# Will this change to a Trainium2 kernel pass its check?

The kernel runs 3 model parts in a row (qwen306, citri, f5) on the 8 cores of one Trainium2 chip. It is written with Tile and Bass and kept as a source tree under src/, which a build step joins into one file. The check builds it, runs it in the instruction-level simulator with the race detector on, and compares the outputs with a reference. The source before the change passes.

## The change

~~~diff
--- a/src/qwen306/attn.py
+++ b/src/qwen306/attn.py
@@ -14,11 +14,13 @@
     top = stat[:, N_MAX + h : N_MAX + h + 1]
     softmax.row_max(nc, top, ps[:, :end])
     nc.vector.tensor_scalar(k.sb("q.diag", j % 2)[:, h, :], k.consts.ident[:], top, None, ALU.mult)
+def next_bank(k):
+    k.turn_st += 1
+    return B_ST[k.turn_st % len(B_ST)]
 def weigh(k, j, g):
     nc, qkt, pt = k.nc, k.sb("q.qkt"), k.sb("q.pt", j % 2)
     n = min(2, j + 1 - g)
-    ps = k.bank(B_ST[(k.turn_st) % len(B_ST)], [P, n, HEADS, P], F32, "st")
-    k.turn_st += 1
+    ps = k.bank(next_bank(k), [P, n, HEADS, P], F32, "st")
     for i in range(n):
         key = g + i
         nc.tensor.matmul(ps[:, i], lhsT=qkt[:, 2, key * P : (key + 1) * P], rhs=qkt[:, 0:2, j * P : (j + 1) * P], start=True, stop=False)
--- a/src/qwen306/boot.py
+++ b/src/qwen306/boot.py
@@ -12,11 +12,12 @@
     for n, _, _ in WEIGHTS:
         w = k.sb(f"q.w{n}")
         burst(k, f"w{n}", [(w, w[:], k.ins[f"qwen306_w_{n}"][:, :].rearrange("(p k) c -> p k c", k=KT))])
+def load_gains(k):
+    rows = k.sb("q.rows")
+    burst(k, "gains", [(rows, rows[:, at : at + size], k.ins[f"qwen306_{n}"][:].unsqueeze(0)) for n, at, size in GAINS], k.nc.scalar)
 def load_tables(k):
-    raw, rows = k.sb("q.raw"), k.sb("q.rows")
-    moves = [(rows, rows[:, at : at + size], k.ins[f"qwen306_{n}"][:].unsqueeze(0)) for n, at, size in GAINS]
-    moves += [(raw, raw[:, i, :, :], k.ins[f"qwen306_{n}"][:, :].rearrange("(p r) c -> p r c", p=P)) for i, n in enumerate(("cos", "sin"))]
-    burst(k, "tables", moves)
+    raw = k.sb("q.raw")
+    burst(k, "tables", [(raw, raw[:, i, :, :], k.ins[f"qwen306_{n}"][:, :].rearrange("(p r) c -> p r c", p=P)) for i, n in enumerate(("cos", "sin"))])
 def load_own(k, pid):
     nc, x, own = k.nc, k.ins["qwen306_x"], k.sb("q.own")
     nc.sync.dma_start(own[:LEN_B, :], x[bass.ds(pid * LEN_B + FIRST_B, LEN_B), :])
--- a/src/qwen306/pipeline.py
+++ b/src/qwen306/pipeline.py
@@ -2,49 +2,53 @@
 from src.common.types import ENG
 from src.qwen306 import attn, boot, proj, qkv
 from src.qwen306.config import B_EARLY, B_GRAM, B_QKV, B_TURN, B_XT, HEADS, TILES
-AHEAD = 4
+AHEAD = 3
 def prologue(k):
     warm.hold(k, B_TURN, 6)
+    qkv.turn_x(k, 0, B_XT[0])
+    qkv.row_scale(k, 0, B_GRAM)
+    warm.hold(k, B_TURN, 8)
+    boot.spread_gains(k)
+    boot.fold_gain(k)
+    qkv.scale_rows(k, 0, qkv.project(k, 0, B_EARLY[0]))
+    qkv.turn_x(k, 1, B_XT[1])
+    qkv.row_scale(k, 1, B_GRAM)
+    boot.turn_rows(k)
+    ps = qkv.project(k, 1, B_EARLY[2])
+    boot.turn_columns(k)
+    qkv.scale_rows(k, 1, ps)
+    qkv.turn_x(k, 2, B_XT[2])
+    qkv.row_scale(k, 2, B_GRAM)
+    qkv.turn_x(k, 3, B_XT[0])
+    qkv.scale_rows(k, 2, qkv.project(k, 2, B_EARLY[0]))
+    qkv.row_scale(k, 3, B_GRAM)
+    qkv.turn_x(k, 4, B_XT[1])
     for j in range(2):
-        qkv.turn_x(k, j, B_XT[j])
-        qkv.row_scale(k, j, B_GRAM)
-    boot.spread_gains(k)
-    boot.turn_rows(k)
-    boot.fold_gain(k)
-    for j in range(AHEAD):
-        ps = qkv.project(k, j, B_EARLY[0])
-        if j == 0:
-            boot.turn_columns(k)
-        qkv.scale_rows(k, j, ps)
-        qkv.turn_x(k, j + 2, B_XT[j % 3])
-        if j + 2 <= AHEAD:
-            qkv.row_scale(k, j + 2, B_GRAM)
-        if j >= 2:
-            qkv.rope(k, j - 2)
-            qkv.turn_qk(k, j - 2)
+        qkv.rope(k, j)
+        qkv.turn_qk(k, j)
     for h in range(HEADS):
         attn.scores(k, 0, h)
 def step(k, j):
-    ahead = j + 1 < TILES
-    if ahead:
+    groups = list(range(0, j + 1, 2))
+    if j + 1 < TILES:
         attn.scores(k, j + 1, 0)
-    if j + 2 < TILES:
-        qkv.rope(k, j + 2)
-    groups = list(range(0, j + 1, 2))
     for g in groups[:2]:
         attn.weigh(k, j, g)
-    if ahead:
+    if j + 1 < TILES:
         attn.scores(k, j + 1, 1)
     for g in groups[2:]:
         attn.weigh(k, j, g)
+    if j:
+        attn.turn_mix(k, j - 1)
+    ps = qkv.project(k, j + AHEAD, B_QKV) if j + AHEAD < TILES else None
     if j + 2 < TILES:
+        qkv.rope(k, j + 2)
         qkv.turn_qk(k, j + 2)
+    if ps:
+        qkv.scale_rows(k, j + AHEAD, ps)
     attn.mix(k, j)
-    if j + AHEAD < TILES:
-        qkv.scale_rows(k, j + AHEAD, qkv.project(k, j + AHEAD, B_QKV))
-    attn.turn_mix(k, j)
     if j + AHEAD + 1 < TILES:
-        qkv.row_scale(k, j + AHEAD + 1, B_QKV)
+        qkv.row_scale(k, j + AHEAD + 1, attn.next_bank(k))
     if j + AHEAD + 2 < TILES:
         qkv.turn_x(k, j + AHEAD + 2, B_TURN)
 def run(k):
--- a/src/schedule.py
+++ b/src/schedule.py
@@ -62,10 +62,11 @@
     with k.tc.manual_schedule(engines={ENG.SP, ENG.Pool, ENG.DVE}):
         warm.start(k)
         k.consts = consts.Consts(k)
+        q_boot.load_gains(k)
         q_boot.load_x(k, range(1))
+        q_boot.load_weights(k)
+        q_boot.load_x(k, range(1, 2))
         q_boot.load_tables(k)
-        q_boot.load_x(k, range(1, 2))
-        q_boot.load_weights(k)
         q_boot.load_x(k, range(2, q_config.TILES))
         for j in range(q_config.TILES):
             k.nc.gpsimd.memset(k.sb("q.qkv", j)[:, 512:513], 1.0)
~~~

## Review

The diff reorders prologue and step in src/qwen306/pipeline.py and lowers AHEAD from 4 to 3. This look reads the whole of that file: what does run do after the last step, and which calls there depend on the order that the hunk changes?

~~~text
$ cat -n src/qwen306/pipeline.py | sed -n '1,75p'
1	from src.common import warm
2	from src.common.types import ENG
3	from src.qwen306 import attn, boot, proj, qkv
4	from src.qwen306.config import B_EARLY, B_GRAM, B_QKV, B_TURN, B_XT, HEADS, TILES
5	AHEAD = 4
6	def prologue(k):
7	    warm.hold(k, B_TURN, 6)
8	    for j in range(2):
9	        qkv.turn_x(k, j, B_XT[j])
10	        qkv.row_scale(k, j, B_GRAM)
11	    boot.spread_gains(k)
12	    boot.turn_rows(k)
13	    boot.fold_gain(k)
14	    for j in range(AHEAD):
15	        ps = qkv.project(k, j, B_EARLY[0])
16	        if j == 0:
17	            boot.turn_columns(k)
18	        qkv.scale_rows(k, j, ps)
19	        qkv.turn_x(k, j + 2, B_XT[j % 3])
20	        if j + 2 <= AHEAD:
21	            qkv.row_scale(k, j + 2, B_GRAM)
22	        if j >= 2:
23	            qkv.rope(k, j - 2)
24	            qkv.turn_qk(k, j - 2)
25	    for h in range(HEADS):
26	        attn.scores(k, 0, h)
27	def step(k, j):
28	    ahead = j + 1 < TILES
29	    if ahead:
30	        attn.scores(k, j + 1, 0)
31	    if j + 2 < TILES:
32	        qkv.rope(k, j + 2)
33	    groups = list(range(0, j + 1, 2))
34	    for g in groups[:2]:
35	        attn.weigh(k, j, g)
36	    if ahead:
37	        attn.scores(k, j + 1, 1)
38	    for g in groups[2:]:
39	        attn.weigh(k, j, g)
40	    if j + 2 < TILES:
41	        qkv.turn_qk(k, j + 2)
42	    attn.mix(k, j)
43	    if j + AHEAD < TILES:
44	        qkv.scale_rows(k, j + AHEAD, qkv.project(k, j + AHEAD, B_QKV))
45	    attn.turn_mix(k, j)
46	    if j + AHEAD + 1 < TILES:
47	        qkv.row_scale(k, j + AHEAD + 1, B_QKV)
48	    if j + AHEAD + 2 < TILES:
49	        qkv.turn_x(k, j + AHEAD + 2, B_TURN)
50	def run(k):
51	    k.turn_st = 0
52	    with k.tc.manual_schedule(engines={ENG.PE, ENG.Activation, ENG.DVE, ENG.Pool}):
53	        prologue(k)
54	    x = proj.open_exchange(k)
55	    with k.tc.manual_schedule(engines={ENG.PE, ENG.Activation, ENG.DVE}):
56	        for j in range(TILES):
57	            step(k, j)
58	            if j == 2:
59	                proj.send_early(k, x)
60	    proj.send_late(k, x)
61	    warm.hold(k, B_QKV, 14)
62	    x.close()
~~~

Run calls send_early after step 2 and send_late after the loop, and the changed step j turns only mix j-1. From lines 54-60 this look follows proj: which turned mix tiles do send_early and send_late read, and does proj turn the last one?

~~~text
$ cat -n src/qwen306/proj.py | sed -n '1,70p'
1	from src.common.exchange import Exchange
2	from src.common.matmul import accumulate, flip
3	from src.common.norms import inv_sqrt, mean_square
4	from src.common.types import ALU, F32, P
5	from src.qwen306.config import B_H2, B_PROJ, EPS, FIRST_B, KT, LEN_B, WIDTH
6	WORD = "R p h (S t) -> S p (R h) t"
7	def open_exchange(k):
8	    every = k.sb("q.mixall")
9	    return Exchange(k, "mix", [every[:, :, LEN_B:], every[:, :, :LEN_B]])
10	def send_early(k, x):
11	    x.send(k.sb("q.mix")[:, :, :FIRST_B], scatter=WORD)
12	def send_late(k, x):
13	    x.send(k.sb("q.mix")[:, :, FIRST_B:], scatter=WORD)
14	def project(k):
15	    nc, every, x1 = k.nc, k.sb("q.mixall"), k.sb("q.x1")
16	    ps = k.bank(B_PROJ, [P, WIDTH], F32, "wo")
17	    for n in range(2):
18	        col = slice(512 * n, 512 * n + 512)
19	        accumulate(nc, ps[:, col], [(every[:, c, :], k.stream.take(f"q.wo{c // 4}")[:, c % 4, col]) for c in range(16)])
20	        nc.vector.tensor_tensor(x1[:, col], ps[:, col], k.sb("q.own")[:, col], ALU.add)
21	    for i in range(4):
22	        k.stream.done(f"q.wo{i}")
23	def norm(k):
24	    nc, x1, h2, stat = k.nc, k.sb("q.x1"), k.sb("q.h2"), k.sb("q.stat2")
25	    mean_square(nc, stat[:, 0:1], x1[:], WIDTH, k.sb("q.waste")[:])
26	    inv_sqrt(k, stat[:, 1:2], stat[:, 0:1], EPS)
27	    nc.vector.tensor_scalar(h2[:], x1[:], stat[:, 1:2], None, ALU.mult)
28	    ps = flip(k, B_H2, [h2[:, i * P : (i + 1) * P] for i in range(KT)], P, "h2t")
29	    for i in range(KT):
30	        nc.vector.tensor_scalar(k.sb("q.h2t")[:, i, :], ps[:, i, :], k.vec.col("qwen306_g_m", i), None, ALU.mult)
~~~

The diff moves the calls of attn.turn_mix and attn.mix in step, and adds next_bank in src/qwen306/attn.py, which attn.weigh now calls. This look reads that file: which tiles and banks does each of these functions write and read, and where do they rotate?

~~~text
$ cat -n src/qwen306/attn.py | sed -n '1,75p'
1	from src.common import softmax
2	from src.common.types import ACT, ALU, F32, P
3	from src.qwen306.config import B_PV, B_S, B_ST, B_TURN, HEAD, HEADS
4	N_MAX, N_INV = 8, 10
5	def scores(k, j, h):
6	    nc, qkt, stat, end = k.nc, k.sb("q.qkt"), k.sb("q.stat", j), (j + 1) * P
7	    one = end <= 512
8	    ps = k.bank(B_S + h if one else B_S, [P, 512 if one else 1024], F32, "s")
9	    query = qkt[:, h, j * P : end]
10	    for c in range(0, end, 512):
11	        e = min(end, c + 512)
12	        nc.tensor.matmul(ps[:, c:e], lhsT=query, rhs=qkt[:, 2, c:e], start=True, stop=e < end)
13	    nc.tensor.matmul(ps[:, j * P : end], lhsT=k.consts.ident[:], rhs=k.consts.causal[:], start=False, stop=True)
14	    top = stat[:, N_MAX + h : N_MAX + h + 1]
15	    softmax.row_max(nc, top, ps[:, :end])
16	    nc.vector.tensor_scalar(k.sb("q.diag", j % 2)[:, h, :], k.consts.ident[:], top, None, ALU.mult)
17	def weigh(k, j, g):
18	    nc, qkt, pt = k.nc, k.sb("q.qkt"), k.sb("q.pt", j % 2)
19	    n = min(2, j + 1 - g)
20	    ps = k.bank(B_ST[(k.turn_st) % len(B_ST)], [P, n, HEADS, P], F32, "st")
21	    k.turn_st += 1
22	    for i in range(n):
23	        key = g + i
24	        nc.tensor.matmul(ps[:, i], lhsT=qkt[:, 2, key * P : (key + 1) * P], rhs=qkt[:, 0:2, j * P : (j + 1) * P], start=True, stop=False)
25	        if key == j:
26	            nc.tensor.matmul(ps[:, i], lhsT=k.consts.ident[:], rhs=k.consts.causal_t[:], start=False, stop=False)
27	        nc.tensor.matmul(ps[:, i], lhsT=k.consts.ones[:], rhs=k.sb("q.diag", j % 2)[:], start=False, stop=True)
28	    nc.scalar.activation(pt[:, g : g + n], ps[:], ACT.Exp)
29	def mix(k, j):
30	    nc, pt, stat, out = k.nc, k.sb("q.pt", j % 2), k.sb("q.stat", j), k.sb("q.mixrow", j % 2)
31	    ps = k.bank(B_PV, [P, HEADS, HEAD + 1], F32, "pv")
32	    for h in range(HEADS):
33	        for i in range(j + 1):
34	            nc.tensor.matmul(ps[:, h, :], lhsT=pt[:, i, h, :], rhs=k.sb("q.qkv", i)[:, 384:513], start=i == 0, stop=i == j)
35	    inv = stat[:, N_INV : N_INV + HEADS]
36	    nc.vector.reciprocal(inv, ps[:, :, HEAD])
37	    for h in range(HEADS):
38	        nc.scalar.activation(out[:, h, :], ps[:, h, :HEAD], ACT.Copy, scale=inv[:, h : h + 1])
39	def turn_mix(k, j):
40	    nc, row = k.nc, k.sb("q.mixrow", j % 2)
41	    ps = k.bank(B_TURN, [P, HEADS, P], k.sb("q.mixrow").dtype, "mixt")
42	    for h in range(HEADS):
43	        nc.tensor.transpose(ps[:, h, :], row[:, h, :], k.consts.ident[:])
44	    nc.vector.tensor_copy(k.sb("q.mix")[:, :, j * P : (j + 1) * P], ps[:])
~~~

In proj.py lines 10-13 send_early reads q.mix up to FIRST_B and send_late the rest; proj turns no q.mix tile, while attn.py line 44 writes q.mix. Following the import in proj.py line 5: what are FIRST_B, TILES and the banks named in the diff?

~~~text
$ cat -n src/qwen306/config.py | sed -n '1,60p'
1	NAME = "qwen306"
2	TOKENS, WIDTH, HIDDEN = 1024, 1024, 3072
3	HEADS, HEAD = 2, 128
4	TILES, KT = TOKENS // 128, WIDTH // 128
5	FIRST_B, LEN_B, LEN_A = 384, 80, 48
6	SCALE, EPS = 0.088388348, 1e-6
7	COLS = ("core_a", "core_b", "hbm")
8	SHARDS = {"qwen306_w_q": (None, COLS), "qwen306_w_k": (None, COLS), "qwen306_w_v": (None, COLS)}
9	B_S, B_ST, B_PV, B_QKV, B_TURN = 0, (2, 3, 4), 5, 6, 7
10	B_XT, B_EARLY, B_GRAM = (2, 3, 4), (6, 0, 1), 5
11	B_PROJ, B_H2, B_GATE, B_UP, B_HID, B_DOWN = 6, 4, (0, 2), (1, 3), (4, 5), 6
12	VECTORS = [("qwen306_g_m", 8)]
~~~

attn.py line 44 writes one 128-column part of q.mix per turn_mix, and the diff shifts it to j-1. This look searches all of src: does anything else call turn_mix or write or read q.mix, and where is it allocated?

~~~text
$ grep -rnE 'turn_mix|q\.mix\b|turn_st|q\.mixrow|q\.mixall' src
src/qwen306/proj.py:8:    every = k.sb("q.mixall")
src/qwen306/proj.py:11:    x.send(k.sb("q.mix")[:, :, :FIRST_B], scatter=WORD)
src/qwen306/proj.py:13:    x.send(k.sb("q.mix")[:, :, FIRST_B:], scatter=WORD)
src/qwen306/proj.py:15:    nc, every, x1 = k.nc, k.sb("q.mixall"), k.sb("q.x1")
src/qwen306/attn.py:20:    ps = k.bank(B_ST[(k.turn_st) % len(B_ST)], [P, n, HEADS, P], F32, "st")
src/qwen306/attn.py:21:    k.turn_st += 1
src/qwen306/attn.py:30:    nc, pt, stat, out = k.nc, k.sb("q.pt", j % 2), k.sb("q.stat", j), k.sb("q.mixrow", j % 2)
src/qwen306/attn.py:39:def turn_mix(k, j):
src/qwen306/attn.py:40:    nc, row = k.nc, k.sb("q.mixrow", j % 2)
src/qwen306/attn.py:41:    ps = k.bank(B_TURN, [P, HEADS, P], k.sb("q.mixrow").dtype, "mixt")
src/qwen306/attn.py:44:    nc.vector.tensor_copy(k.sb("q.mix")[:, :, j * P : (j + 1) * P], ps[:])
src/qwen306/plan.py:25:    p.add("q.mixrow", [P, HEADS, HEAD], BF16, b, z, copies=2)
src/qwen306/plan.py:26:    p.add("q.mix", [P, HEADS, TOKENS], BF16, b, z)
src/qwen306/plan.py:27:    p.add("q.mixall", [P, 16, P], BF16, b, "q_proj")
src/qwen306/pipeline.py:45:    attn.turn_mix(k, j)
src/qwen306/pipeline.py:51:    k.turn_st = 0
~~~

The grep over src shows one turn_mix call, pipeline.py line 45; config gives FIRST_B 384, so send_early covers 128-column tiles 0 to 2. From plan.py lines 25-27: where are q.mix, q.pt, q.rows and q.raw placed, and for how long?

~~~text
$ cat -n src/qwen306/plan.py | sed -n '1,60p'
1	from src.common.stream import Load
2	from src.common.types import BF16, F32, P
3	from src.qwen306.config import HEAD, HEADS, KT, TILES, TOKENS, WIDTH
4	def buffers(p):
5	    a, b, z = "q_boot", "q_attn", "q_attn"
6	    p.add("q.x", [P, WIDTH], BF16, a, z, copies=TILES)
7	    p.add("q.xt", [P, KT, P], BF16, a, z, copies=TILES)
8	    p.add("q.wqkv", [P, KT, 512], BF16, a, z)
9	    for n, cols in (("q", 256), ("k", 128), ("v", 128)):
10	        p.add(f"q.w{n}", [P, KT, cols], BF16, a)
11	    p.add("q.rows", [1, 1280], BF16, a)
12	    p.add("q.ga", [P, KT], F32, a)
13	    p.add("q.raw", [P, 2, 8, 64], BF16, a)
14	    p.add("q.flat", [P, TOKENS], BF16, a)
15	    p.add("q.trig", [P, TILES, 2, 64], BF16, a, z)
16	    p.add("q.gain", [P, 3, HEAD], BF16, a, z)
17	    p.add("q.stat", [P, 16], F32, a, z, copies=TILES)
18	    p.add("q.waste", [P, WIDTH], BF16, a, "q_proj")
19	    p.add("q.qkv", [P, 528], BF16, a, z, copies=TILES)
20	    p.add("q.rope", [P, 3, 384], BF16, a, z, copies=2)
21	    p.add("q.roped", [P, 384], BF16, a, z, copies=2)
22	    p.add("q.qkt", [P, 3, TOKENS], BF16, b, z)
23	    p.add("q.diag", [P, HEADS, P], BF16, b, z, copies=2)
24	    p.add("q.pt", [P, TILES, HEADS, P], BF16, b, z, copies=2)
25	    p.add("q.mixrow", [P, HEADS, HEAD], BF16, b, z, copies=2)
26	    p.add("q.mix", [P, HEADS, TOKENS], BF16, b, z)
27	    p.add("q.mixall", [P, 16, P], BF16, b, "q_proj")
28	    p.add("q.own", [P, WIDTH], BF16, a, "q_proj")
29	    p.add("q.x1", [P, WIDTH], F32, "q_proj", "q_ffn")
30	    p.add("q.stat2", [P, 4], F32, "q_proj")
31	    p.add("q.h2", [P, WIDTH], BF16, "q_proj")
32	    p.add("q.h2t", [P, KT, P], BF16, "q_proj", "q_ffn")
33	    p.add("q.act", [P, 512], BF16, "q_ffn", copies=2)
34	    p.add("q.hid", [P, 512], BF16, "q_ffn", copies=2)
35	    p.add("q.hidt", [P, 24, P], BF16, "q_ffn")
36	    p.add("q.y0", [P, WIDTH], BF16, "q_ffn", "c_0")
37	    p.add("q.y0all", [P, 8, WIDTH], BF16, "q_ffn", "c_1")
38	def loads():
39	    out = [Load(f"q.wo{i}", "qwen306_w_o", (512 * i, 512 * i + 512), (0, WIDTH)) for i in range(4)]
40	    for j in range(3):
41	        for w in ("gate", "up"):
42	            out += [Load(f"q.{w}{j}{half}", f"qwen306_w_{w}", (512 * half, 512 * half + 512), (1024 * j, 1024 * j + 1024)) for half in range(2)]
43	    out += [Load(f"q.down{i}", "qwen306_w_down", (512 * i, 512 * i + 512), (0, WIDTH)) for i in range(6)]
44	    return out
~~~

The plan lines printed with the grep leave open how a send handles unwritten columns. From proj.py line 1: which instructions does Exchange.send issue on the q.mix slice?

~~~text
$ cat -n src/common/exchange.py | sed -n '1,80p'
1	from concourse.libnrt import ArmIdentity, get_dma_mask_from_physical, logical_to_physical_core_id
2	from src.common.types import CORES, ENG
3	ALL = [list(range(CORES))]
4	NODE = 128
5	class Exchange:
6	    def __init__(self, k, name, outs):
7	        self.k, self.name, self.outs = k, name, outs
8	        self.flow = k.tc.collective(replica_groups=ALL, shared_outs=outs, sems=len(outs))
9	        self.handle = self.flow.__enter__()
10	        self.due, self.sent = {}, 0
11	    def send(self, in_, gather=None, scatter=None):
12	        i, self.sent = self.sent, self.sent + 1
13	        word = {"repeat": gather} if gather else {"rearrange": scatter}
14	        self.due[i] = self.handle.remote_dma_broadcast_einops(self.outs[i], in_, remote_sem=self.handle.sems[i], **word)
15	    def deliver(self, moves):
16	        i, self.sent = self.sent, self.sent + 1
17	        sem, out = self.handle.sems[i], self.outs[i]
18	        for arm in self.k.tc.SwitchCoreId([ENG.Pool], n=NODE):
19	            me, first = arm.logical % CORES, arm.logical - arm.logical % CORES
20	            place = [int(logical_to_physical_core_id(first + r)) for r in range(CORES)]
21	            if not moves[me]:
22	                self.handle.wait_entry_barrier(synchronizes=[out])
23	            for rank, dst, src in moves[me]:
24	                at, wires = ArmIdentity(place[rank], n=NODE).pa, get_dma_mask_from_physical(int(arm), place[rank])
25	                self.handle.remote_dma(dst, src, remote_sem=sem, pid=at.pnc, routing_id=at.rid, dma_engine_mask=wires)
26	            due = sum(get_dma_mask_from_physical(place[r], int(arm)).bit_count() for r in range(CORES) for m in moves[r] if m[0] == me)
27	            if due:
28	                self.handle.wait_inc(sem, due, acquire=[out])
29	    def receive(self, i, hold=False):
30	        self.handle.wait_inc(self.handle.sems[i], self.due.pop(i), acquire=[self.outs[i]], block_collective=hold)
31	    def close(self):
32	        for i in sorted(self.due):
33	            self.receive(i)
34	        self.flow.__exit__(None, None, None)
~~~

The diff also splits load_tables and moves boot.spread_gains, turn_rows and fold_gain, which pipeline.py lines 11-17 call. This look reads boot.py: what do burst and the gain and table consumers read and write, and on which engines?

~~~text
$ cat -n src/qwen306/boot.py | sed -n '1,75p'
1	import concourse.bass as bass
2	from src.common.matmul import accumulate
3	from src.common.stream import burst
4	from src.common.types import ACT, ALU, BF16, F32, P
5	from src.qwen306.config import B_EARLY, FIRST_B, HEAD, KT, LEN_A, LEN_B, SCALE, TILES
6	GAINS = (("g_a", 0, 1024), ("g_qn", 1024, HEAD), ("g_kn", 1024 + HEAD, HEAD))
7	WEIGHTS = (("q", 0, 256), ("k", 256, 384), ("v", 384, 512))
8	def load_x(k, tiles):
9	    for j in tiles:
10	        burst(k, f"x{j}", [(k.sb("q.x", j), k.sb("q.x", j)[:], k.ins["qwen306_x"][j * P : (j + 1) * P, :])])
11	def load_weights(k):
12	    for n, _, _ in WEIGHTS:
13	        w = k.sb(f"q.w{n}")
14	        burst(k, f"w{n}", [(w, w[:], k.ins[f"qwen306_w_{n}"][:, :].rearrange("(p k) c -> p k c", k=KT))])
15	def load_tables(k):
16	    raw, rows = k.sb("q.raw"), k.sb("q.rows")
17	    moves = [(rows, rows[:, at : at + size], k.ins[f"qwen306_{n}"][:].unsqueeze(0)) for n, at, size in GAINS]
18	    moves += [(raw, raw[:, i, :, :], k.ins[f"qwen306_{n}"][:, :].rearrange("(p r) c -> p r c", p=P)) for i, n in enumerate(("cos", "sin"))]
19	    burst(k, "tables", moves)
20	def load_own(k, pid):
21	    nc, x, own = k.nc, k.ins["qwen306_x"], k.sb("q.own")
22	    nc.sync.dma_start(own[:LEN_B, :], x[bass.ds(pid * LEN_B + FIRST_B, LEN_B), :])
23	    nc.sync.dma_start(own[LEN_B:, :], x[bass.ds(pid * LEN_A, LEN_A), :])
24	def spread_gains(k):
25	    nc, rows, ga, gain, ones = k.nc, k.sb("q.rows"), k.sb("q.ga"), k.sb("q.gain"), k.consts.ones
26	    ps = k.bank(B_EARLY[1], [P, 512], F32, "gains")
27	    by_tile = rows[:, : KT * P].rearrange("o (p k) -> o k p", k=KT)
28	    for i in range(KT):
29	        accumulate(nc, ps[:, 256 + i : 257 + i], [(by_tile[:, i, :], ones[0:1, 0:1])])
30	    accumulate(nc, ps[:, :256], [(ones[0:1, :], rows[:, KT * P :])])
31	    nc.vector.tensor_copy(ga[:], ps[:, 256 : 256 + KT])
32	    for h, (source, scale) in enumerate(((0, SCALE), (0, SCALE), (1, 1.0))):
33	        nc.scalar.activation(gain[:, h, :], ps[:, source * HEAD : (source + 1) * HEAD], ACT.Copy, scale=scale)
34	def fold_gain(k):
35	    w, ga = k.sb("q.wqkv"), k.sb("q.ga")
36	    for i in range(KT):
37	        g = ga[:, i : i + 1]
38	        for n, lo, hi in WEIGHTS:
39	            if n == "v":
40	                k.nc.scalar.activation(w[:, i, lo:hi], k.sb(f"q.w{n}")[:, i, :], ACT.Copy, scale=g)
41	            else:
42	                k.nc.vector.tensor_scalar(w[:, i, lo:hi], k.sb(f"q.w{n}")[:, i, :], g, None, ALU.mult)
43	def turn_rows(k):
44	    nc, raw, flat = k.nc, k.sb("q.raw"), k.sb("q.flat")
45	    ps = k.bank(B_EARLY[2], [P, 8, P], BF16, "trig")
46	    for r in range(8):
47	        for i in range(2):
48	            nc.tensor.transpose(ps[64 * i : 64 * i + 64, r, :], raw[:, i, r, :], k.consts.ident[:])
49	    nc.scalar.activation(flat[:].rearrange("q (p r) -> q p r", r=8), ps[:].rearrange("q r p -> q p r"), ACT.Copy)
50	def turn_columns(k):
51	    nc, flat, trig = k.nc, k.sb("q.flat"), k.sb("q.trig")
52	    ps = k.bank(B_EARLY[1], [P, TILES, P], BF16, "trig2")
53	    for j in range(TILES):
54	        nc.tensor.transpose(ps[:, j, :], flat[:, j * P : (j + 1) * P], k.consts.ident[:])
55	    nc.scalar.activation(trig[:], ps[:].rearrange("p j (i c) -> p j i c", i=2), ACT.Copy)
~~~

The changed prologue alters the order of qkv.turn_x, row_scale, project, scale_rows, rope and turn_qk. This look reads qkv.py, imported in pipeline.py line 3: which tile copies and banks does each function use?

~~~text
$ cat -n src/qwen306/qkv.py | sed -n '1,75p'
1	from src.common.matmul import accumulate, flip
2	from src.common.norms import inv_sqrt, mean_square
3	from src.common.types import ACT, ALU, F32, P
4	from src.qwen306.config import B_TURN, EPS, HEAD, KT, WIDTH
5	S_MS, S_R, H_MS, H_R = 0, 1, 2, 5
6	def row_scale(k, j, bank):
7	    nc, stat, xt = k.nc, k.sb("q.stat", j), k.sb("q.xt", j)
8	    ps = k.bank(bank, [P, P], F32, "gram")
9	    accumulate(nc, ps[:], [(xt[:, i, :], xt[:, i, :]) for i in range(KT)])
10	    square = stat[:, S_MS : S_MS + 1]
11	    nc.vector.scalar_tensor_tensor(k.sb("q.waste")[:, :P], ps[:], 1.0 / WIDTH, k.consts.ident[:], ALU.mult, ALU.mult, accum_out=square)
12	    inv_sqrt(k, stat[:, S_R : S_R + 1], square, EPS)
13	def turn_x(k, j, bank):
14	    x = k.sb("q.x", j)[:].rearrange("t (p i) -> t i p", i=KT)
15	    ps = flip(k, bank, [x[:, i, :] for i in range(KT)], P, "xt")
16	    k.nc.vector.tensor_copy(k.sb("q.xt", j)[:], ps[:])
17	def project(k, j, bank):
18	    xt, w = k.sb("q.xt", j), k.sb("q.wqkv")
19	    ps = k.bank(bank, [P, 512], F32, "qkv")
20	    accumulate(k.nc, ps[:], [(xt[:, i, :], w[:, i, :]) for i in range(KT)])
21	    return ps
22	def scale_rows(k, j, ps):
23	    stat, qkv = k.sb("q.stat", j), k.sb("q.qkv", j)
24	    k.nc.scalar.activation(qkv[:, :512], ps[:], ACT.Copy, scale=stat[:, S_R : S_R + 1])
25	    for h in range(3):
26	        mean_square(k.nc, stat[:, H_MS + h : H_MS + h + 1], qkv[:, h * HEAD : (h + 1) * HEAD], HEAD, k.sb("q.waste")[:, :HEAD])
27	    inv_sqrt(k, stat[:, H_R : H_R + 3], stat[:, H_MS : H_MS + 3], EPS)
28	def rope(k, j):
29	    nc, stat, qkv, gain, trig = k.nc, k.sb("q.stat", j), k.sb("q.qkv", j), k.sb("q.gain"), k.sb("q.trig")
30	    work, out = k.sb("q.rope", j % 2), k.sb("q.roped", j % 2)
31	    for h in range(3):
32	        part = slice(h * HEAD, (h + 1) * HEAD)
33	        nc.vector.scalar_tensor_tensor(work[:, 0, part], qkv[:, part], stat[:, H_R + h : H_R + h + 1], gain[:, h, :], ALU.mult, ALU.mult)
34	    halves = lambda ap: ap.rearrange("p (h s c) -> p h s c", h=3, s=2)
35	    src, straight, cross, turned = (halves(ap) for ap in (work[:, 0, :], work[:, 1, :], work[:, 2, :], out[:]))
36	    cos, sin = (trig[:, j, i, :].unsqueeze(1).to_broadcast([P, 3, 64]) for i in range(2))
37	    for s, op in ((0, ALU.subtract), (1, ALU.add)):
38	        nc.vector.tensor_tensor(straight[:, :, s, :], src[:, :, s, :], cos, ALU.mult)
39	        nc.vector.tensor_tensor(cross[:, :, s, :], src[:, :, 1 - s, :], sin, ALU.mult)
40	        nc.vector.tensor_tensor(turned[:, :, s, :], straight[:, :, s, :], cross[:, :, s, :], op)
41	def turn_qk(k, j):
42	    out = k.sb("q.roped", j % 2)
43	    ps = flip(k, B_TURN, [out[:, h * HEAD : (h + 1) * HEAD] for h in range(3)], P, "qkt")
44	    k.nc.scalar.activation(k.sb("q.qkt")[:, :, j * P : (j + 1) * P], ps[:], ACT.Copy)
~~~

Exchange.send lines 11-14 pass the q.mix slice straight to the remote broadcast, with no fill. Open hazards: unwritten q.mix columns, the gains burst queue, bank sharing by next_bank. This look asks where burst, bank and sb are defined in src/common.

~~~text
$ grep -rnE 'def (burst|bank|sb|hold|start|flip|accumulate)|self\.(pools|banks)|dma_start|tile_critical|wait_ge|then_inc|memset|psum' src
src/citri/squeeze.py:10:    k.nc.gpsimd.memset(packs[:], 0.0)
src/citri/entry.py:24:    k.nc.gpsimd.memset(all_edges[:], 0.0)
src/schedule.py:55:    with tc.sbuf_pool(name="arena", bufs=1) as sbuf, tc.psum_pool(name="banks", bufs=1) as psum:
src/schedule.py:56:        k.arena = Arena(make_plan(sheets), sbuf, psum)
src/schedule.py:71:            k.nc.gpsimd.memset(k.sb("q.qkv", j)[:, 512:513], 1.0)
src/qwen306/boot.py:22:    nc.sync.dma_start(own[:LEN_B, :], x[bass.ds(pid * LEN_B + FIRST_B, LEN_B), :])
src/qwen306/boot.py:23:    nc.sync.dma_start(own[LEN_B:, :], x[bass.ds(pid * LEN_A, LEN_A), :])
src/common/warm.py:5:def start(k):
src/common/warm.py:6:    k.nc.vector.memset(k.sb("warm")[:], 0.0)
src/common/warm.py:7:def hold(k, bank, count, after=None):
src/common/ctx.py:5:    def sb(self, name, copy=0):
src/common/ctx.py:7:    def bank(self, first, shape, dtype, name="ps"):
src/common/arena.py:51:    def __init__(self, plan, sbuf, psum):
src/common/arena.py:52:        self.plan, self.sbuf, self.psum = plan, sbuf, psum
src/common/arena.py:65:    def bank(self, first, shape, dtype, name):
src/common/arena.py:69:        return self.psum.tile(list(shape), dtype, name=label, tag=label, offset=first * BANK)
src/common/home.py:5:    k.nc.sync.dma_start(out, src, cond=k.pid_sync < 1)
src/common/stream.py:33:            with self.k.tc.tile_critical(name=f"load_{load.name}", done={(self.sems[slot], 16 * len(load.parts)): [t]}) as section:
src/common/stream.py:35:                    self.k.nc.sync.dma_start(dst, src).then_inc(self.sems[slot], 16)
src/common/stream.py:53:def burst(k, name, moves, engine=None):
src/common/stream.py:58:    with k.tc.tile_critical(name=f"burst_{name}", done={(sem, 16 * len(moves)): tiles}):
src/common/stream.py:60:            (engine or k.nc.sync).dma_start(dst, src).then_inc(sem, 16)
src/common/consts.py:17:        nc.vector.memset(self.minus_half[:], -0.5)
src/common/consts.py:19:        nc.vector.memset(self.ones32[:], 1.0)
src/common/consts.py:20:        nc.vector.memset(self.ones[:], 1.0)
src/common/consts.py:21:        nc.vector.memset(self.causal[:], 0.0)
src/common/consts.py:22:        nc.vector.memset(self.ident32[:], 1.0)
src/common/consts.py:26:        nc.vector.memset(self.causal_t[:], 0.0)
src/common/vectors.py:18:        self.k.nc.gpsimd.memset(self.k.sb(f"vec.{sheet.name}.rows")[:], 0.0)
src/common/matmul.py:2:def accumulate(nc, out, pairs):
src/common/matmul.py:5:def flip(k, bank, blocks, width, name="flip"):
src/f5/qkv.py:4:    k.nc.vector.memset(k.sb("f.v")[:], 1.0)
src/f5/qkv.py:5:    k.nc.vector.memset(k.sb("f.qkt")[HEAD:, :, :], 1.0)
~~~

From the q.mix slices that proj.py lines 11 and 13 send: does the library or simulator detect a read of SBUF bytes that nothing has written, and how does it report that?

~~~text
$ grep -rnE '[Uu]ninit|[Uu]nwritten|never written|not been written|before (it is )?writ|without a writ' lib/concourse
(library or docs, not printed)
~~~

The src grep placed burst at stream.py line 53; the library grep pointed to bass_interp_rust.pyi lines 453-465, whose note says unwritten bytes raise by default. Which semaphore does burst use, and could the gains burst on Activation share it with another burst?

~~~text
$ cat -n src/common/stream.py | sed -n '1,64p'
1	from src.common.order import wait_for
2	from src.common.types import BF16, P, row_bytes
3	SLOT = 8192
4	SLOTS, MORE = 12, 4
5	def plan(p, first, grown, last):
6	    p.add("ring", [P, SLOT // 2], BF16, first, last, copies=SLOTS)
7	    p.add("ring.more", [P, SLOT // 2], BF16, grown, last, copies=MORE)
8	class Part:
9	    def __init__(self, source, rows, cols, at=0):
10	        self.source, self.rows, self.cols, self.at = source, rows, cols, at
11	class Load:
12	    def __init__(self, name, source=None, rows=None, cols=None, parts=None):
13	        self.name, self.parts = name, parts or [Part(source, rows, cols)]
14	        rows = self.parts[0].rows
15	        self.shape = [P, (rows[1] - rows[0]) // P, sum(p.cols[1] - p.cols[0] for p in self.parts)]
16	        assert row_bytes(self.shape, BF16) <= SLOT, name
17	    def moves(self, tile, ins):
18	        for p in self.parts:
19	            (r0, r1), (c0, c1) = p.rows, p.cols
20	            yield tile[:, :, p.at : p.at + c1 - c0], ins[p.source][r0:r1, c0:c1].rearrange("(k p) c -> p k c", p=P)
21	class Stream:
22	    def __init__(self, k, loads):
23	        self.k, self.loads, self.next, self.freed, self.eager, self.slots = k, loads, 0, 0, True, SLOTS
24	        self.tiles = {}
25	        self.sems = [k.tc.alloc_semaphore(f"ring{i}") for i in range(SLOTS + MORE)]
26	    def fill(self, count, after=None):
27	        for _ in range(min(count, len(self.loads) - self.next)):
28	            n, load = self.next, self.loads[self.next]
29	            slot = n % (SLOTS + MORE)
30	            assert n - self.freed < self.slots, load.name
31	            home = ("ring", slot) if slot < SLOTS else ("ring.more", slot - SLOTS)
32	            t = self.k.arena.fresh(*home, load.shape)
33	            with self.k.tc.tile_critical(name=f"load_{load.name}", done={(self.sems[slot], 16 * len(load.parts)): [t]}) as section:
34	                for dst, src in load.moves(t, self.k.ins):
35	                    self.k.nc.sync.dma_start(dst, src).then_inc(self.sems[slot], 16)
36	            if after is not None:
37	                wait_for(self.k, section, after, "the wires carry an exchange until then")
38	                after = None
39	            self.tiles[load.name] = t
40	            self.next += 1
41	    def take(self, name):
42	        return self.tiles[name]
43	    def done(self, name):
44	        assert self.loads[self.freed].name == name, f"{name} is used out of order"
45	        self.freed += 1
46	        if self.eager:
47	            self.fill(1)
48	    def top_up(self, count, after):
49	        self.fill(min(count, self.freed + self.slots - self.next), after)
50	    def grow(self):
51	        self.slots += MORE
52	        self.top_up(MORE, None)
53	def burst(k, name, moves, engine=None):
54	    sem, tiles = k.tc.alloc_semaphore(f"burst_{name}"), []
55	    for t, _, _ in moves:
56	        if not any(t is u for u in tiles):
57	            tiles.append(t)
58	    with k.tc.tile_critical(name=f"burst_{name}", done={(sem, 16 * len(moves)): tiles}):
59	        for _, dst, src in moves:
60	            (engine or k.nc.sync).dma_start(dst, src).then_inc(sem, 16)
~~~

Each burst allocates its own semaphore, named after the burst, and counts 16 per move, so gains and tables share no count. Bank release in the arena and the engine order of the Activation burst were not read and stay open. Does the check report the missing q.mix columns first?

## Verdict

1. Old step j runs mix(j), then turn_mix(j) (pipeline.py 42-45). attn.py 44 writes q.mix columns j*128 to (j+1)*128. The grep over src shows this as the one writer and pipeline.py 45 as the one call.
2. The change turns mix j-1 in step j, but run is unchanged: send_early follows step 2 (lines 58-59) and send_late the loop (line 60), with no final turn.
3. FIRST_B is 384 (config.py 5), three tiles. At send_early tiles 0 and 1 are turned; columns 256-383 are unwritten in program order. TILES is 8; tile 7, columns 896-1023, is never written, yet send_late reads it (proj.py 13).
4. Exchange.send passes the slice on unfilled. The library note says unwritten bytes raise by default. No memset of q.mix appears in the grep. This is the heaviest risk.
5. Coverage of turn_x (0-4, then j+5), row_scale (0-3, then j+4), project (0-2, then j+3) and rope (0-1, then j+2) stays complete.
6. Banks: project's result is pending in bank 1 while turn_columns uses 0 (prologue), and in bank 6 while turn_qk uses 7 (step); row_scale in step takes 2-4. These do not collide by number with the pending result; the release code in the arena was not read, open.
7. Gains and tables have separate semaphores (stream.py 54-60). Activation queue order was not read, open, weighed lower.

Forecast: bad read.

## The check

~~~text
tile_stack_qwen306_citri_f5.py: 41 modules, 1386 lines
E   concourse.bass_interp.WorkerFailure: Worker process crashed during simulation: 5 (exit code 1), 8 (exit code 1)
E   Worker 5 raised RuntimeError: Attempt to read data for sbuf tensor q_mix_0_104_671 (id: 76) accessed memory that's partially uninitialized [len(self.mem_ids) = 205]
E   caused by RuntimeError: in instruction I-823: OpDebugInfo(OpDebugInfoData { op_name: None, tensorizer_id: None, filename: Some("tile_stack_qwen306_citri_f5.py"), lineno: Some(233), bass_funcname: Some("common_exchange__Exchange.send"), kernel_name: Some("test_tile_stack_qwen306_citri_f5:timed_kernel"), 
E   (The other workers' errors are in this exception's `raised`, and on stderr.)
1 failed
~~~

## Finding the cause

The check reported a partially uninitialized read of q_mix in Exchange.send, the predicted kind; the message does not name which send. From pipeline.py run in the changed tree: which lines place send_early and the last turn_mix relative to the manual blocks?

~~~text
$ cat -n src/qwen306/pipeline.py | sed -n '32,68p'
32	    groups = list(range(0, j + 1, 2))
33	    if j + 1 < TILES:
34	        attn.scores(k, j + 1, 0)
35	    for g in groups[:2]:
36	        attn.weigh(k, j, g)
37	    if j + 1 < TILES:
38	        attn.scores(k, j + 1, 1)
39	    for g in groups[2:]:
40	        attn.weigh(k, j, g)
41	    if j:
42	        attn.turn_mix(k, j - 1)
43	    ps = qkv.project(k, j + AHEAD, B_QKV) if j + AHEAD < TILES else None
44	    if j + 2 < TILES:
45	        qkv.rope(k, j + 2)
46	        qkv.turn_qk(k, j + 2)
47	    if ps:
48	        qkv.scale_rows(k, j + AHEAD, ps)
49	    attn.mix(k, j)
50	    if j + AHEAD + 1 < TILES:
51	        qkv.row_scale(k, j + AHEAD + 1, attn.next_bank(k))
52	    if j + AHEAD + 2 < TILES:
53	        qkv.turn_x(k, j + AHEAD + 2, B_TURN)
54	def run(k):
55	    k.turn_st = 0
56	    with k.tc.manual_schedule(engines={ENG.PE, ENG.Activation, ENG.DVE, ENG.Pool}):
57	        prologue(k)
58	    x = proj.open_exchange(k)
59	    with k.tc.manual_schedule(engines={ENG.PE, ENG.Activation, ENG.DVE}):
60	        for j in range(TILES):
61	            step(k, j)
62	            if j == 2:
63	                proj.send_early(k, x)
64	    proj.send_late(k, x)
65	    warm.hold(k, B_QKV, 14)
66	    x.close()
~~~

This look searches check.log: which source line does I-823 carry, and do workers 5 and 8 report the same instruction?

~~~text
$ grep -rnE 'I-[0-9]+|uninitialized|send_early|send_late' check.log
18:RuntimeError: in instruction I-823: OpDebugInfo(OpDebugInfoData { op_name: None, tensorizer_id: None, filename: Some("tile_stack_qwen306_citri_f5.py"), lineno: Some(233), bass_funcname: Some("common_exchange__Exchange.send"), kernel_name: Some("test_tile_stack_qwen306_citri_f5:time
34:RuntimeError: Attempt to read data for sbuf tensor q_mix_0_104_671 (id: 76) accessed memory that's partially uninitialized [len(self.mem_ids) = 205]
36:RuntimeError: in instruction I-823: OpDebugInfo(OpDebugInfoData { op_name: None, tensorizer_id: None, filename: Some("tile_stack_qwen306_citri_f5.py"), lineno: Some(233), bass_funcname: Some("common_exchange__Exchange.send"), kernel_name: Some("test_tile_stack_qwen306_citri_f5:time
52:RuntimeError: Attempt to read data for sbuf tensor q_mix_0_104_671 (id: 76) accessed memory that's partially uninitialized [len(self.mem_ids) = 205]
67:E   Worker 5 raised RuntimeError: Attempt to read data for sbuf tensor q_mix_0_104_671 (id: 76) accessed memory that's partially uninitialized [len(self.mem_ids) = 205]
68:E   caused by RuntimeError: in instruction I-823: OpDebugInfo(OpDebugInfoData { op_name: None, tensorizer_id: None, filename: Some("tile_stack_qwen306_citri_f5.py"), lineno: Some(233), bass_funcname: Some("common_exchange__Exchange.send"), kernel_name: Some("test_tile_stack_qwen306
~~~

The verdict left the arena's handling of banks open. The src grep placed Arena.bank at src/common/arena.py line 65: how does a new bank tile take over from an earlier one on the same bytes, as next_bank now makes row_scale do?

~~~text
$ cat -n src/common/arena.py | sed -n '48,80p'
48	    def floor(self):
49	        return {s: sum(b.total for b in self.buffers.values() if b.first <= i <= b.last) for s, i in self.stages.items()}
50	class Arena:
51	    def __init__(self, plan, sbuf, psum):
52	        self.plan, self.sbuf, self.psum = plan, sbuf, psum
53	        self.live, self.count = {}, 0
54	    def tile(self, name, copy=0):
55	        if (name, copy) not in self.live:
56	            self.live[name, copy] = self.fresh(name, copy)
57	        return self.live[name, copy]
58	    def fresh(self, name, copy=0, shape=None, dtype=None):
59	        b = self.plan.buffers[name]
60	        self.count += 1
61	        shape, dtype = list(shape or b.shape), dtype or b.dtype
62	        assert row_bytes(shape, dtype) <= b.each, name
63	        label = f"{name}_{copy}_{self.count}".replace(".", "_")
64	        return self.sbuf.tile(shape, dtype, name=label, tag=label, offset=b.offset + (copy % b.copies) * b.each)
65	    def bank(self, first, shape, dtype, name):
66	        self.count += 1
67	        label = f"{name}_{self.count}".replace(".", "_")
68	        assert first * BANK + row_bytes(shape, dtype) <= 8 * BANK and shape[0] <= P, label
69	        return self.psum.tile(list(shape), dtype, name=label, tag=label, offset=first * BANK)
~~~

Pipeline lines 54-66 show send_early after step 2 and no last turn; check.log lines 18 and 36 carry the same I-823 but no send name; arena.bank lines 65-69 take a fresh tile at the bank's offset. Does the kernel pass once each q.mix part is turned before its send?

The message names q_mix, read partially uninitialized by I-823 in Exchange.send. The change makes step j call turn_mix(k, j - 1) (pipeline.py 41-42) where the old step turned mix j itself, and leaves run as it was. send_early after step 2 (lines 62-63) sends columns below FIRST_B = 384, but columns 256 to 383 are written by turn_mix(2), which comes in step 3. send_late (line 64) sends columns 384 to 1023, but columns 896 to 1023 need turn_mix(7), which nothing calls. The lines read do not show which of the two sends I-823 is; it is likely the early one, and both need the cure. The patch puts the early send after step 3, which holds turn_mix(2), and turns the last tile after the loop, before the late send.

~~~diff
--- a/src/qwen306/pipeline.py
+++ b/src/qwen306/pipeline.py
@@ -59,8 +59,9 @@
     with k.tc.manual_schedule(engines={ENG.PE, ENG.Activation, ENG.DVE}):
         for j in range(TILES):
             step(k, j)
-            if j == 2:
+            if j == 3:
                 proj.send_early(k, x)
+        attn.turn_mix(k, TILES - 1)
     proj.send_late(k, x)
     warm.hold(k, B_QKV, 14)
     x.close()
~~~

The uninitialized read of q_mix should go away: all three tiles of the early send and all five of the late send are written before them. The check likely passes; the Activation queue order of the gains burst has not been read and is the remaining risk.

~~~text
tile_stack_qwen306_citri_f5.py: 41 modules, 1387 lines
Relative error of output 0 in the simulator: 3.323e-03
Relative error of output 1 in the simulator: 3.894e-03
Relative error of output 2 in the simulator: 4.717e-03
1 passed
~~~

The fix was run again with one part left out at a time (lines of the changed kernel):
- src/qwen306/pipeline.py:62: needed; without it: E   concourse.bass_interp.WorkerFailure: Worker process crashed during simulation: 1 (exit code 1), 5 (exit code 1)
- src/qwen306/pipeline.py:64: needed; without it: E   concourse.bass_interp.WorkerFailure: Worker process crashed during simulation: 5 (exit code 1), 6 (exit code 1), 7 (exit code 1)

## Why

In src/qwen306/pipeline.py the changed step j calls turn_mix for tile j-1, while run still called send_early after step 2 and turned no tile after the loop. The early send reads q.mix columns 0 to 383, of which turn_mix(2) in step 3 writes 256 to 383; the late send reads 384 to 1023, and turn_mix(7), which writes 896 to 1023, was never called. The check stopped on a partially uninitialized read of q_mix in Exchange.send, without saying which send. Sending early after step 3 and turning tile 7 after the loop passed; with either part left out, workers crashed, though the printed lines do not name that error. In these sources, the versions that passed called turn_mix for every tile of a q.mix slice before its send, and the failing change did not.

Read before the verdict: src/qwen306/pipeline.py:1-75, src/qwen306/proj.py:1-70, src/qwen306/attn.py:1-75, src/qwen306/config.py:1-60, src/qwen306/plan.py:1-60, src/common/exchange.py:1-80, src/qwen306/boot.py:1-75, src/qwen306/qkv.py:1-75, src/common/stream.py:1-64.
